# Will this change to a Trainium2 kernel pass its check?

The kernel runs 3 model parts in a row (internlm, longf, tinymoe) on the 8 cores of one Trainium2 chip. It is written with Tile and Bass and kept as a source tree under src/, which a build step joins into one file. The check builds it, runs it in the instruction-level simulator with the race detector on, and compares the outputs with a reference. The source before the change passes.

## The change

~~~diff
--- a/src/internlm/output.py
+++ b/src/internlm/output.py
@@ -29,10 +29,11 @@
 def own_far(plan, i):
     return plan.y_far[:, i * FAR_COLUMNS : (i + 1) * FAR_COLUMNS]
 def project_far(k, plan, i):
-    out = k.far.take("far", [P, FAR_COLUMNS], F32)
+    out = plan.far_sums[i] = k.far.take("far", [P, FAR_COLUMNS], F32)
     heads = [(plan.mix_all[i][:, r, g, :], plan.w_far[:, r, g, :]) for r in range(CORES) for g in range(QUERIES)]
     chain(k.nc, out[:], [(k.consts.ident[:], own_far(plan, i)), *heads])
-    copy(k.nc, "act", own_far(plan, i), out[:])
+def copy_far(k, plan, i):
+    copy(k.nc, "act", own_far(plan, i), plan.far_sums[i][:])
 def send_far(link, plan):
     pairs = [(lambda rank: plan.far[rank, :, :], plan.y_far[:]), (lambda rank: plan.first[rank, :, :], plan.y_first[:])]
     plan.landed = link.to_first([plan.far[:, :, :], plan.first[:, :, :]], pairs)
--- a/src/internlm/plan.py
+++ b/src/internlm/plan.py
@@ -64,7 +64,7 @@
         self.small = s.ring("small", [P, 4, QUERIES], F32, 4, "attn1")
         self.mix = k.area(X_OWN, Y_ALL).ring("mix", [P, QUERIES, P], BF16, TILES, "attn1-attn2")
         self.scaled, self.flipped, self.projected, self.raws, self.heads = {}, {}, {}, {}, {}
-        self.scores, self.scored, self.weighted, self.mixed = {}, {}, {}, {}
+        self.scores, self.scored, self.weighted, self.mixed, self.far_sums = {}, {}, {}, {}, {}
     def angles_of(self, i):
         part = next(n for n, tiles in enumerate(ANGLE_PARTS) if i in tiles)
         return [t[:, i - ANGLE_PARTS[part][0], :] for t in self.angles[part]]
--- a/src/schedule.py
+++ b/src/schedule.py
@@ -88,6 +88,7 @@
             "near_sum": lambda i: output1.near_sum(k, self.link, p, i),
             "heads": lambda i: output1.gather_heads(self.link, p, i),
             "far_out": lambda i: output1.project_far(k, p, i),
+            "far_copy": lambda i: output1.copy_far(k, p, i),
             "first_sum": lambda: output1.sum_rows(k, p, 0),
             "send_far": lambda: output1.send_far(self.link, p),
             "store_near": lambda *tiles: output1.store_near(k, p, tiles),
--- a/src/score.py
+++ b/src/score.py
@@ -33,6 +33,7 @@
 near_sum = step("near_sum")
 heads = step("heads")
 far_out = step("far_out")
+far_copy = step("far_copy")
 first_sum = step("first_sum")
 load_far = step("load_far")
 send_far = step("send_far")
@@ -86,28 +87,28 @@
     square(4, 1), add_squares(4), mix(3), q(4, 0), near_part(3), q(4, 1), raise_heads(4), turn(4),
 )
 CROSSING = (
-    near_sum(1), q(0, 0), near_sum(2), q(0, 1), raise_query(), near_sum(3), heads(1), heads(2), mark_sent(1), load_lift(1, 1, after=1),
+    near_sum(1), q(0, 0), near_sum(2), q(0, 1), raise_query(), near_sum(3), wake(16), mark_sent(1), load_lift(1, 1, after=1),
     load_lift(0, 1),
-    flip_heads(4), score(4), flip2(0), begin_weights(4), project2(0), flip2(1), flip_heads2(0), project2(1), flip_heads2(1), flip2(2),
-    project2(2), flip_heads2(2),
+    flip_heads(4), score(4), flip2(0), begin_weights(4), project2(0), flip2(1), flip_heads2(0), project2(1), wake(8), flip_heads2(1), flip2(2),
+    project2(2), mark(2), hold_sends(2), heads(1), flip_heads2(2), wake(6),
 )
 LONGF = (
-    near_attend(0), near_attend(1), near(0), wake(10), near_attend(2), near_attend(3), heads(3), mark_sent(2),
-    load_lift(0, 0, after=2), load_lower(0), load_small(),
-    end_weights(4), flip_weights(4), flip_rows(), mix(4), wake(8),
-    near(1), near_part(4, "act", "act"), far_out(1), near(2), near(3), near(4), wake(4), near(5), near(6), heads(4),
-    near_sum(4), turn_query(), flip_query(), weigh2(0), wake(8),
-    near(7), mark_sent(3), load_lift(2, 1, after=3), load_lift(2, 0), far_out(2), flip2(3), project2(3), weigh2(1), flip_heads2(3),
-    score(0), far_out(3), widen_gain(),
+    near_attend(0), near_attend(1), near(0), wake(16), near_attend(2), near_attend(3), heads(2), mark_sent(3),
+    load_lift(0, 0, after=3), load_lower(0), load_small(),
+    end_weights(4), flip_weights(4), flip_rows(), mix(4), wake(16),
+    near(1), near_part(4, "act", "act"), far_out(1), near(2), near(3), near(4), far_copy(1), wake(8), near(5), near(6), heads(3),
+    near_sum(4), far_out(2), wake(8),
+    near(7), heads(4), mark_sent(4), load_lift(2, 1, after=4), load_lift(2, 0), far_copy(2), turn_query(), far_out(3), far_copy(3), flip2(3),
+    project2(3), flip_query(), weigh2(0), flip_heads2(3), score(0), widen_gain(),
 )
 TINYMOE = (
-    flip3(), flip_weights2(0), mix2(0), begin_weights(0), weigh2(2), flip_weights2(1), lift(0, 0), mix2(1), end_weights(0), lift(0, 1),
-    flip_weights2(2), weigh2(3), mix2(2), lift(0, 2), flip_weights(0), lift(0, 3), flip_weights2(3), mix(0), heads(0), mix2(3), far_out(4),
-    load_own(), links(0), own(0), load_lower(1), load_lift(3),
-    load_lower(2), lift(1, 0), scales(), near_part(0), lift(1, 1), far_out(0), lift(1, 2), factors(), gate(0), lift(1, 3), gate(1),
+    flip3(), begin_weights(0), weigh2(1), flip_weights2(0), lift(0, 0), mix2(0), end_weights(0), lift(0, 1), flip_weights2(1), weigh2(2),
+    flip_weights(0), lift(0, 2), mix2(1), mix(0), heads(0), weigh2(3), lift(0, 3), flip_weights2(2), far_out(4), mix2(2), far_copy(4),
+    flip_weights2(3), mix2(3), load_own(), links(0), own(0), near_part(0), load_lower(1), load_lift(3),
+    load_lower(2), lift(1, 0), scales(), lift(1, 1), far_out(0), lift(1, 2), far_copy(0), factors(), gate(0), lift(1, 3), gate(1),
     spread_norm(0), spread_norm(1), first_sum(), lower(0), lift(2, 0), lift(2, 1), own(1), lift(2, 2), lift(2, 3), own(2), mark_sent(6),
     load_lift(4, after=6), load_lower(3), load_lower(4), gate(2), lower(1), expert(3), own_lift(0), own_lift(1), own_lift(2),
     own_lower(0), own_lower(1), own_lower(2), own(3), own_lower(3), own_lower(4), own_lower(5), own(4), links(1), send_far(),
-    store_near(1, 2, 3, 4), expert(4), own(5), store_far(), lower(4), finish(0), own(6), own(7), finish(1), finish(2),
+    store_near(1, 2, 3, 4), store_far(), expert(4), own(5), lower(4), finish(0), own(6), own(7), finish(1), finish(2),
 )
 
~~~

## Review

The change moves the copy of the far sums out of project_far into a new step and reorders the score. This look at src/schedule.py is to find out what the steps heads, mark_sent, hold_sends, wake and send_far run.

~~~text
$ cat -n src/schedule.py | sed -n '81,160p'
81	            "weigh": lambda i: attention1.weigh(k, p, i),
82	            "begin_weights": lambda i: attention1.begin_weights(k, p, i),
83	            "end_weights": lambda i: attention1.end_weights(k, p, i),
84	            "flip_weights": lambda i, *engines: attention1.flip_weights(k, p, i, engines or ("dve", "act")),
85	            "score": lambda i: attention1.score_heads(k, p, i),
86	            "mix": lambda i: attention1.mix_values(k, p, i),
87	            "near_part": lambda i, *engines: output1.near_part(k, self.link, p, i, engines or ("act", "dve")),
88	            "near_sum": lambda i: output1.near_sum(k, self.link, p, i),
89	            "heads": lambda i: output1.gather_heads(self.link, p, i),
90	            "far_out": lambda i: output1.project_far(k, p, i),
91	            "first_sum": lambda: output1.sum_rows(k, p, 0),
92	            "send_far": lambda: output1.send_far(self.link, p),
93	            "store_near": lambda *tiles: output1.store_near(k, p, tiles),
94	            "store_far": lambda: output1.store_far(k, self.link, p),
95	        }
96	    def longf(self):
97	        k, p = self.k, self.two
98	        def own_links():
99	            self.connect([t[:] for t in (p.mix_all, p.midT_all, *p.parts, self.one.near_parts[0])], 5, "own")
100	        def last_links():
101	            arrivals = (p.midT_all[:], self.three.parts[:], self.three.y_all[:], self.one.far[:, :, :], self.one.first[:, :, :])
102	            self.connect(arrivals, 4, "last")
103	        group = attention2.near_group()
104	        tile = attention2.tile_group
105	        near_steps = (
106	            lambda: near.begin_projection(k, p, self.one),
107	            lambda: near.end_projection(k, p),
108	            lambda: near.norm_mid(k, p),
109	            lambda: near.flip_mid(k, p),
110	            lambda: near.lift(k, p),
111	            lambda: near.begin_lower(k, p),
112	            lambda: near.lower(k, self.link, p),
113	            lambda: near.sum_parts(k, self.link, p),
114	        )
115	        near_attention = (
116	            lambda: attention2.score_heads(k, p, group),
117	            lambda: attention2.soften(k, p, group),
118	            lambda: attention2.flip_weights(k, p, group),
119	            lambda: (attention2.mix_values(k, p, group, p.near_mix[:]), attention2.gather_near(self.link, p)),
120	        )
121	        own_steps = (
122	            lambda: attention2.scatter_own(self.link, p),
123	            lambda: own.project(k, p),
124	            lambda: own.gather_mid(k, self.link, p),
125	            lambda: own.scatter_parts(self.link, p, 0),
126	            lambda: own.scatter_parts(self.link, p, 1),
127	            lambda: own.add(k, p),
128	            lambda: own.finish(k, p),
129	            lambda: own.send(self.link, p),
130	        )
131	        return {
132	            "mark": lambda n: k.marks.pass_by(k.nc.tensor, n),
133	            "mark_sent": lambda n: k.marks.pass_by(k.nc.gpsimd, n),
134	            "hold_sends": lambda n: k.marks.hold_sends(n),
135	            "late_consts": lambda: k.consts.late(),
136	            "wake": lambda n: keep_warm(k.nc, k.flips.take("warm", [P, P], F32)[:], k.consts.ident[:], n),
137	            "warm": lambda n, bank=0: keep_warm(k.nc, k.arena.psum("warm", [P, 512], F32, bank)[:], p.w_o[:, 0, 0:512], 2 * n),
138	            "near_consts": lambda: near.constants(k, p),
139	            "flip_rows": lambda: params2.flip_rows(k, p),
140	            "spread_norm": lambda n: own.spread_norm(k, p, n),
141	            "flip2": lambda j: tokens2.flip_tokens(k, p, self.one, j),
142	            "project2": lambda j: qkv2.project(k, p, j),
143	            "flip_heads2": lambda j: qkv2.flip_heads(k, p, j),
144	            "links": lambda n: (own_links, last_links)[n](),
145	            "load_heads": lambda: self.load(loads2.head_loads(k, p, self.pool_core)),
146	            "load_biases": lambda: self.load(loads2.bias_loads(k, p, self.core)),
147	            "load_rows": lambda: self.load(loads2.row_loads(k, p)),
148	            "load_own": lambda: loads2.load_own_rows(k, p, self.one),
149	            "weigh2": lambda j: attention2.weigh(k, p, tile(j)),
150	            "flip_weights2": lambda j: attention2.flip_weights(k, p, tile(j)),
151	            "mix2": lambda j: attention2.mix_values(k, p, tile(j), attention2.owned(p, j)),
152	            "near_attend": lambda n: near_attention[n](),
153	            "near": lambda n: near_steps[n](),
154	            "own": lambda n: own_steps[n](),
155	            "own_lift": lambda f: own.lift(k, p, f),
156	            "own_lower": lambda s: own.lower(k, p, s),
157	        }
158	    def tinymoe(self):
159	        k, p = self.k, self.three
160	        sums, hidden = {}, {}
~~~

The step functions are printed: the new score adds mark(2), hold_sends(2) and mark_sent(4). This search is to find out where marks are created, passed and held.

~~~text
$ grep -rnE 'marks|Marks|hold_sends|pass_by|keep_warm|LATER_SENDS|far_sums|y_far' src
src/score.py:59:hold_sends = step("hold_sends")
src/schedule.py:4:from src.common.pe import keep_warm
src/schedule.py:27:LATER_SENDS = 9
src/schedule.py:50:        self.connect([t[:] for t in arrivals], len(arrivals), spare=LATER_SENDS)
src/schedule.py:132:            "mark": lambda n: k.marks.pass_by(k.nc.tensor, n),
src/schedule.py:133:            "mark_sent": lambda n: k.marks.pass_by(k.nc.gpsimd, n),
src/schedule.py:134:            "hold_sends": lambda n: k.marks.hold_sends(n),
src/schedule.py:136:            "wake": lambda n: keep_warm(k.nc, k.flips.take("warm", [P, P], F32)[:], k.consts.ident[:], n),
src/schedule.py:137:            "warm": lambda n, bank=0: keep_warm(k.nc, k.arena.psum("warm", [P, 512], F32, bank)[:], p.w_o[:, 0, 0:512], 2 * n),
src/internlm/tokens.py:28:    mine = plan.y_far[:, i * FAR_COLUMNS : (i + 1) * FAR_COLUMNS]
src/internlm/output.py:30:    return plan.y_far[:, i * FAR_COLUMNS : (i + 1) * FAR_COLUMNS]
src/internlm/output.py:37:    pairs = [(lambda rank: plan.far[rank, :, :], plan.y_far[:]), (lambda rank: plan.first[rank, :, :], plan.y_first[:])]
src/internlm/output.py:47:        own = plan.y_far[:].rearrange("p (i c) -> p i c", i=TILES)
src/internlm/plan.py:40:        self.y_far = s.take("y_far", [P, TILES * FAR_COLUMNS], BF16, "load-moe")
src/common/stream.py:11:    def __init__(self, tc, marks, ring=12, soft=3):
src/common/stream.py:12:        self.tc, self.nc, self.marks, self.count = tc, tc.nc, marks, 0
src/common/stream.py:21:                    self.marks.hold(getattr(self.nc, group[0][1].queue), mark)
src/common/order.py:1:class Marks:
src/common/order.py:4:    def pass_by(self, engine, n):
src/common/order.py:9:    def hold_sends(self, n):
src/common/pe.py:13:def keep_warm(nc, out, rows, count):
src/common/program.py:3:from src.common.order import Marks
src/common/program.py:11:        self.marks = Marks(tc)
src/common/program.py:12:        self.stream = Stream(tc, self.marks)
~~~

The file src/common/program.py was named by the search as the place where Marks and Stream are built. This look is to find out the sizes and banks of the rings far, flips and parts.

~~~text
$ cat -n src/common/program.py | sed -n '1,60p'
1	from src.common.arena import END, SMALL, Area, Arena, Banks
2	from src.common.consts import Consts
3	from src.common.order import Marks
4	from src.common.stream import Stream
5	CONSTANTS_END = SMALL + 1376
6	class Program:
7	    def __init__(self, tc, ins, outs, stack):
8	        self.tc, self.nc, self.ins, self.outs = tc, tc.nc, ins, outs
9	        self.arena = Arena(tc, stack)
10	        self.consts = Consts(self.nc, Area(self.arena, SMALL, CONSTANTS_END))
11	        self.marks = Marks(tc)
12	        self.stream = Stream(tc, self.marks)
13	        self.flips = Banks(self.arena, [0, 1])
14	        self.spread = Banks(self.arena, [2, 3, 4, 5])
15	        self.pairs = Banks(self.arena, [2, 3])
16	        self.wide = Banks(self.arena, [2, 3, 4, 5], width=2)
17	        self.turns = Banks(self.arena, [5, 4])
18	        self.mixes = Banks(self.arena, [5])
19	        self.heads = Banks(self.arena, [7, 6])
20	        self.parts = Banks(self.arena, [4, 5])
21	        self.far = Banks(self.arena, [6, 7])
22	        self.near = Banks(self.arena, [2, 3])
23	        self.scores = Banks(self.arena, [4, 5, 0, 1, 0, 1, 0, 1, 0, 1])
24	        self.sums = Banks(self.arena, [6, 7])
25	        self.lifts = Banks(self.arena, [2, 3, 4, 5])
26	        self.lone = Banks(self.arena, [0])
27	        self.own = Banks(self.arena, [0, 4, 5])
28	    def area(self, start=CONSTANTS_END, end=END):
29	        return Area(self.arena, start, end)
~~~

Hazards so far: banks 6 and 7 between far_out and far_copy, a gpsimd hold that may block sends. This search is to find out who takes these banks.

~~~text
$ grep -rnE 'k\.(heads|far|sums|scores|parts|turns|mixes|own|lifts|near|flips|spread|pairs|wide|lone)\b|psum\(' src
src/tinymoe/tokens.py:10:        bank, mine = k.flips.take("flip", [P, SOURCE_STEPS // 2, TOKENS], BF16), range(b, SOURCE_STEPS, 2)
src/tinymoe/tokens.py:21:    total = k.sums.take("squares", [TOKENS, 1], F32)
src/tinymoe/tokens.py:32:    root = k.sums.take("root", [P, TOKENS], F32)
src/tinymoe/tokens.py:35:    factor = k.sums.take("factor", [P, EXPERTS, TOKENS], F32)
src/tinymoe/experts.py:5:    return [k.lifts.take("lift", [P, HIDDEN_STEPS, TOKENS], F32) for _ in range(count)]
src/tinymoe/experts.py:41:    return [k.arena.psum("down3", [TOKENS, BANK_COLUMNS], F32, bank) for bank in (1, 6, 7)][: WIDTH // BANK_COLUMNS]
src/schedule.py:136:            "wake": lambda n: keep_warm(k.nc, k.flips.take("warm", [P, P], F32)[:], k.consts.ident[:], n),
src/schedule.py:137:            "warm": lambda n, bank=0: keep_warm(k.nc, k.arena.psum("warm", [P, 512], F32, bank)[:], p.w_o[:, 0, 0:512], 2 * n),
src/internlm/tokens.py:11:        columns, bank = slice(n * size, (n + 1) * size), k.spread.take("gain", [P, size], F32)
src/internlm/tokens.py:34:        bank = k.flips.take("flip", [P, HALF, P], BF16)
src/internlm/output.py:11:        bank = (k.parts if i else k.far).take("share", [P, READ // 2], F32)
src/internlm/output.py:21:        bank = k.flips.take("sums", [P, READ // 2], F32)[spot, :]
src/internlm/output.py:32:    out = k.far.take("far", [P, FAR_COLUMNS], F32)
src/internlm/attention.py:8:    ring = (k.pairs if i else k.parts) if i < BANK_TILES else k.wide
src/internlm/attention.py:33:        bank = (k.flips if count == TILES else k.turns).take("turn", [P, count, P], BF16)
src/internlm/attention.py:38:    out = (k.sums if i == TILES - 1 else k.mixes).take("mix", [HEAD, QUERIES, P], F32)
src/internlm/qkv.py:11:    plan.projected[i] = k.heads.take("qkv", [P, QKV], F32)
src/internlm/qkv.py:42:    bank = k.flips.take("flip", [P, len(heads), P], BF16)
src/common/arena.py:33:    def psum(self, name, shape, dtype, bank):
src/common/arena.py:55:        return self.arena.psum(name, shape, dtype, bank)
src/longf/params.py:8:    bank = k.flips.take("flip", [P, BLOCKS, 8], BF16)
src/longf/tokens.py:9:    bank = k.flips.take("flip", [P, STEPS, P], BF16)
src/longf/near.py:21:    return [k.near.take(name, [count, HALF], F32) for _ in range(2)]
src/longf/near.py:41:        bank = k.flips.take("flip", [P, STEPS // 2, NEAR], BF16)
src/longf/near.py:48:    bank = k.sums.take("near_hidden", [P, HIDDEN_STEPS, NEAR], F32)
src/longf/own.py:10:    out = k.lone.take("out2", [P, HALF], F32)
src/longf/own.py:19:    bank = k.lone.take("flip", [P, BLOCKS, P], BF16)
src/longf/own.py:28:    out = k.sums.take("spread", [P, HALF], F32)
src/longf/own.py:34:    bank = k.own.take("hidden2", [P, TOKENS], F32)
src/longf/own.py:38:    bank = k.own.take("down2", [P, TOKENS], F32)
src/longf/own.py:53:    bank = k.lone.take("rows", [P, BLOCKS, P], F32)
src/longf/attention.py:23:    out = k.scores.take("score2", [group.count, width], F32)
src/longf/attention.py:44:        bank = k.flips.take("flip", [P, len(group.keys), group.count], BF16)
src/longf/attention.py:51:    sums = k.sums.take("mix2", [P, group.count], F32)
src/longf/qkv.py:7:    out = k.sums.take("qkv2", [P, QKV], F32)
src/longf/qkv.py:12:    bank = k.flips.take("flip", [P, 2, P], BF16)
~~~

The search listed takers of banks 6 and 7: rings heads, far and sums, plus down3, so overlap handling decides. This search is to find out which pages in docs/ describe offset tiles, overlapping placement, tile_critical, collectives and stream.

~~~text
$ grep -rnE 'offset=|overlap|tile_critical|shared_outs|stream=|release|program order|priority' docs
(library or docs, not printed)
~~~

The tinymoe steps are registered in src/schedule.py past line 160, not yet printed. This look is to find out which functions flip3, scales, factors and expert call.

~~~text
$ cat -n src/schedule.py | sed -n '158,215p'
158	    def tinymoe(self):
159	        k, p = self.k, self.three
160	        sums, hidden = {}, {}
161	        def lift(x, *quarters):
162	            for quarter in quarters or range(4):
163	                experts3.lift(k, p, x, quarter, sums.setdefault(x, []))
164	        def gate(x):
165	            hidden[x] = experts3.gate(k, p, x, sums[x])
166	        pipeline = Pipeline(k.tc)
167	        def step(x):
168	            hidden[x] = pipeline.step(k, p, x, hidden[x - 1], self.sums)
169	        def lower(x):
170	            if x == 0:
171	                self.sums = experts3.output_banks(k)
172	            experts3.lower(k, p, x, hidden[x], self.sums)
173	        last_steps = (
174	            lambda: (output3.partial(k, p, self.sums), output3.scatter(self.link, p)),
175	            lambda: output3.finish(k, self.link, p),
176	            lambda: self.link.collect(
177	                [self.two.landed, p.landed],
178	                lambda: (own.store_output(k, self.two), output3.store(k, p)),
179	                ENGINE.SP,
180	                ENGINE.Activation,
181	            ),
182	        )
183	        return {
184	            "load_small": lambda: self.load(loads3.small_loads(k, p)),
185	            "load_lift": lambda x, *which: self.load(loads3.lift_loads(k, p, x, which or (0, 1))),
186	            "load_lower": lambda x: self.load(loads3.lower_loads(k, p, x)),
187	            "widen_gain": lambda: k.nc.scalar.copy(p.gain[:], p.gain_raw[:]),
188	            "flip3": lambda: tokens3.flip_tokens(k, p, self.two),
189	            "scales": lambda: tokens3.scales(k, p),
190	            "factors": lambda: tokens3.factors(k, p),
191	            "lift": lift,
192	            "gate": gate,
193	            "lower": lower,
194	            "expert": step,
195	            "finish": lambda n: last_steps[n](),
196	        }
197	def run(tc, ins, outs, stack):
198	    with tc.manual_schedule():
199	        s = Schedule(Program(tc, ins, outs, stack))
200	        s.begin()
201	        for steps in (score.INTERNLM, score.CROSSING, score.LONGF, score.TINYMOE):
202	            s.play(steps)
203	        s.links.close()
~~~

The ring search showed k.sums at src/longf/attention.py line 51 and k.scores at line 23. This look is to find out how often mix_values and weigh take banks and which tiles they read and write.

~~~text
$ cat -n src/longf/attention.py | sed -n '1,75p'
1	from dataclasses import dataclass
2	from src.common.evac import copy
3	from src.common.pe import chain, flip
4	from src.common.softmax import softmax
5	from src.common.types import BF16, CORES, F32, P
6	from src.longf.config import HEAD, HEADS, NEAR, NEAR_TILES, SCALE, TILES
7	@dataclass(frozen=True)
8	class Group:
9	    queries: slice
10	    count: int
11	    keys: range
12	def near_group():
13	    return Group(slice(1, 2 * NEAR, 2), NEAR, range(NEAR_TILES))
14	def tile_group(j):
15	    return Group(slice(j * P, (j + 1) * P), P, range(max(0, j - 1), min(TILES, j + 2)))
16	def masks(k, plan, group):
17	    if group.count == NEAR:
18	        return [(0, plan.near_mask)]
19	    own = group.queries.start // P
20	    return [(n * P, k.consts.since if key < own else k.consts.upto) for n, key in enumerate(group.keys) if key != own]
21	def score(k, plan, group, h):
22	    width = len(group.keys) * P
23	    out = k.scores.take("score2", [group.count, width], F32)
24	    mine = slice(h * HEAD, (h + 1) * HEAD)
25	    keys = plan.qkT[mine, 1, group.keys[0] * P : (group.keys[-1] + 1) * P]
26	    k.nc.tensor.matmul(out[:], lhsT=plan.qkT[mine, 0, group.queries], rhs=keys, start=True, stop=False)
27	    adds = masks(k, plan, group)
28	    for last, (at, mask) in enumerate(adds, 1):
29	        pair = (k.consts.ident[: group.count, : group.count], mask[:])
30	        chain(k.nc, out[:, at : at + mask.shape[-1]], [pair], start=False, stop=last == len(adds))
31	    return out
32	def score_heads(k, plan, group):
33	    plan.scored[group] = [score(k, plan, group, h)[:] for h in range(HEADS)]
34	def soften(k, plan, group):
35	    tiles = plan.weighted[group] = [plan.weights.take() for _ in range(HEADS)]
36	    flat = [t[: group.count].rearrange("t j r -> t (j r)")[:, : len(group.keys) * P] for t in tiles]
37	    softmax(k.nc, flat, plan.scored[group], SCALE, plan.small.take()[: group.count])
38	def weigh(k, plan, group):
39	    score_heads(k, plan, group)
40	    soften(k, plan, group)
41	def flip_weights(k, plan, group):
42	    turned = []
43	    for h, engine in enumerate(("dve", "act")):
44	        bank = k.flips.take("flip", [P, len(group.keys), group.count], BF16)
45	        weights = plan.weighted[group][h]
46	        flip(k.nc, bank, [weights[: group.count, n, :] for n in range(len(group.keys))], k.consts.ident)
47	        turned.append(plan.weightsT.take())
48	        copy(k.nc, engine, turned[h][:, : len(group.keys), : group.count], bank[:])
49	    plan.weighted[group] = turned
50	def mix_values(k, plan, group, out):
51	    sums = k.sums.take("mix2", [P, group.count], F32)
52	    for h in range(HEADS):
53	        at = 2 * HEADS * HEAD + h * HEAD
54	        turned = plan.weighted[group][h]
55	        pairs = [(plan.qkv[:, key, at : at + HEAD], turned[:, n, : group.count]) for n, key in enumerate(group.keys)]
56	        chain(k.nc, sums[h * HEAD : (h + 1) * HEAD, :], pairs)
57	    copy(k.nc, "act", out, sums[:] if group.count == NEAR else sums[:].rearrange("e (s t) -> e s t", s=CORES))
58	def owned(plan, j):
59	    return plan.mix[:].rearrange("e (s j t) -> e s j t", s=CORES, j=TILES)[:, :, j, :]
60	def gather_near(link, plan):
61	    link.gather(plan.near_mix_all[:], plan.near_mix[:], "R e t -> S e R t")
62	def scatter_own(link, plan):
63	    link.scatter(plan.mix_all[:], plan.mix[:], "R e (S t) -> S e R t")
~~~

mix_values takes one bank per call. The docs search pointed to the Tile page, 02-tile.md, section on tile offsets. This look is to find out what a write on an earlier tile's bytes waits for.

~~~text
$ cat -n docs/trainium-docs/programming-models/02-tile.md | sed -n '46,66p'
(library or docs, not printed)
~~~

02-tile.md lines 46 to 50 showed, for tiles placed with offset=, that the first write to a tile waits for the last use of the tiles written before it on its bytes. The parity of the sums ring rests on each taker being called once per step. This look at src/longf/near.py is to find out which function holds the near_hidden take of line 48 and whether it is in a loop.

~~~text
$ cat -n src/longf/near.py | sed -n '17,76p'
17	    keep(nc, plan.near_mask[:], 1, ALU.is_ge, WINDOW - 1, -2, MASKED)
18	    keep(nc, plan.near_mask[:], -1, ALU.is_ge, WINDOW + 1, 2, MASKED)
19	    k.consts.spread_owners(plan.near_owners[:])
20	def half_tiles(k, name, count=NEAR):
21	    return [k.near.take(name, [count, HALF], F32) for _ in range(2)]
22	def wide_chain(k, out, pairs, start, stop, halves=(0, 1)):
23	    for h in halves:
24	        chain(k.nc, out[h][:], [(lhsT, rhs[:, HALVES[h]]) for lhsT, rhs in pairs], start=start, stop=stop)
25	def begin_projection(k, plan, before):
26	    out = plan.near_out = half_tiles(k, "near_out")
27	    bias = (k.consts.row(ROW_O, ROWS, NEAR), plan.rows[:])
28	    wide_chain(k, out, [bias, *((pick[:], rows_of(before, n)) for n, pick in enumerate(plan.picks))], True, False)
29	def end_projection(k, plan):
30	    wide_chain(k, plan.near_out, [(plan.near_mix_all[:, r, :], plan.w_o[:, r, :]) for r in range(WORKERS)], False, True)
31	def norm_rows(k, plan, out, sums):
32	    count, halves = out.shape[0], [t[:] for t in sums]
33	    scratch = plan.scratch.take()[:count]
34	    row_stats(k.nc, scratch[:, 12:14], halves, scratch[:, 0:12])
35	    standardize(k.nc, [out[:, half] for half in HALVES], halves, scratch[:, 12:14], EPS, scratch[:, 14:17], k.consts.half[:count, :])
36	def norm_mid(k, plan):
37	    plan.near_mid = plan.near_wide.take()
38	    norm_rows(k, plan, plan.near_mid[:], plan.near_out)
39	def flip_mid(k, plan):
40	    for h, engine in enumerate(("act", "dve")):
41	        bank = k.flips.take("flip", [P, STEPS // 2, NEAR], BF16)
42	        flip(k.nc, bank, cut(plan.near_mid[:, HALVES[h]]), k.consts.ident)
43	        for n in range(STEPS // 2):
44	            s = h * STEPS // 2 + n
45	            gain, bias = norm_of(plan, "a", s)
46	            scale_and_shift(k.nc, engine, plan.near_midT[:, s, :], bank[:, n, :], gain, bias)
47	def lift(k, plan):
48	    bank = k.sums.take("near_hidden", [P, HIDDEN_STEPS, NEAR], F32)
49	    ones = k.consts.ident[0:HIDDEN_STEPS, 0:HIDDEN_STEPS].unsqueeze(2).to_broadcast([HIDDEN_STEPS, HIDDEN_STEPS, NEAR])
50	    k.nc.tensor.matmul(bank[:], lhsT=plan.b_up[:], rhs=ones, start=True, stop=False)
51	    for f in range(HIDDEN_STEPS):
52	        pairs = [(plan.w_up[:, s, f * P : (f + 1) * P], plan.near_midT[:, s, :]) for s in range(STEPS)]
53	        chain(k.nc, bank[:, f, :], pairs, start=False, stop=f == HIDDEN_STEPS - 1)
54	    k.nc.scalar.activation(plan.near_hidden[:], bank[:], FN.Gelu_apprx_tanh)
55	def begin_lower(k, plan):
56	    out = plan.near_down = half_tiles(k, "near_down")
57	    wide_chain(k, out, [(k.consts.row(ROW_DOWN, ROWS, NEAR, k.consts.eighth), plan.rows[:])], True, False)
58	    for s in range(STEPS):
59	        h, n = divmod(s, STEPS // 2)
60	        chain(k.nc, out[h][:, n * P : (n + 1) * P], [(plan.near_midT[:, s, :], k.consts.eighth[:])], start=False, stop=False)
61	def lower(k, link, plan):
62	    pairs = [(plan.near_hidden[:, f, :], plan.w_down[:, f, :]) for f in range(HIDDEN_STEPS)]
63	    part = plan.near_wide.take()
64	    for h, engine in enumerate(("act", "dve")):
65	        wide_chain(k, plan.near_down, pairs, False, True, [h])
66	        copy(k.nc, engine, part[:, HALVES[h]], plan.near_down[h][:])
67	    rows.scatter(link, plan.near_parts[:], part[:])
68	def sum_parts(k, link, plan):
69	    out = half_tiles(k, "near_sum", NEAR_OWN)
70	    wide_chain(k, out, [(plan.near_owners[:], plan.near_parts[:])], True, True)
71	    norm_rows(k, plan, plan.near_rows[:], out)
72	    rows.gather(link, plan.near_out_rows[:], plan.near_rows[:])
~~~

The ring search showed k.sums at src/internlm/attention.py line 38 under the condition i equal to TILES minus 1. This look is to find out that function's takes.

~~~text
$ cat -n src/internlm/attention.py | sed -n '1,50p'
1	from src.common.evac import copy
2	from src.common.pe import chain, flip
3	from src.common.softmax import exponents, normalize
4	from src.common.types import BF16, F32, P
5	from src.internlm.config import HEAD, QUERIES, SCALE, TILES
6	BANK_TILES = 4
7	def score(k, plan, i, g):
8	    ring = (k.pairs if i else k.parts) if i < BANK_TILES else k.wide
9	    out = ring.take("score", [P, i + 1, P], F32)
10	    query, keys = plan.qkT[:, i, g, :], plan.qkT[:, :, QUERIES, :]
11	    for first in range(0, i + 1, BANK_TILES):
12	        last = min(first + BANK_TILES, i + 1)
13	        k.nc.tensor.matmul(out[:, first:last, :], lhsT=query, rhs=keys[:, first:last, :], start=True, stop=last <= i)
14	    chain(k.nc, out[:, i, :], [(k.consts.ident[:], k.consts.upto[:])], start=False)
15	    return out
16	def score_heads(k, plan, i):
17	    plan.scores[i] = [score(k, plan, i, g)[:].rearrange("t j r -> t (j r)") for g in range(QUERIES)]
18	def begin_weights(k, plan, i):
19	    tiles = plan.weighted[i] = [plan.weights.take() for _ in range(QUERIES)]
20	    flat = [t[:].rearrange("t j r -> t (j r)")[:, : (i + 1) * P] for t in tiles]
21	    plan.scored[i] = flat, plan.small.take()[:]
22	    exponents(k.nc, flat, plan.scores[i], SCALE, plan.scored[i][1])
23	def end_weights(k, plan, i):
24	    normalize(k.nc, *plan.scored[i])
25	def weigh(k, plan, i):
26	    score_heads(k, plan, i)
27	    begin_weights(k, plan, i)
28	    end_weights(k, plan, i)
29	def flip_weights(k, plan, i, engines=("dve", "act")):
30	    count = i + 1
31	    turned = plan.weightsT.take()
32	    for g, engine in enumerate(engines):
33	        bank = (k.flips if count == TILES else k.turns).take("turn", [P, count, P], BF16)
34	        flip(k.nc, bank, [plan.weighted[i][g][:, j, :] for j in range(count)], k.consts.ident)
35	        copy(k.nc, engine, turned[:, :count, g, :], bank[:])
36	    plan.weighted[i] = turned
37	def mix_values(k, plan, i):
38	    out = (k.sums if i == TILES - 1 else k.mixes).take("mix", [HEAD, QUERIES, P], F32)
39	    chain(k.nc, out[:], [(plan.v[:, j, :], plan.weighted[i][:, j]) for j in range(i + 1)])
40	    plan.mixed[i] = plan.mix.take()
41	    copy(k.nc, "act", plan.mixed[i][:], out[:])
~~~

run in src/schedule.py plays the steps under manual_schedule. This search is to find out where manual schedule order and detected deadlocks are described.

~~~text
$ grep -rnE 'manual_schedule|Manual schedule|Deadlock detected' docs/trainium-docs/programming-models/02-tile.md
(library or docs, not printed)
~~~

The mix function in src/internlm/attention.py depends on TILES, imported from src/internlm/config.py, whose value was not printed. This look is to find out its value, since mix(4) takes from sums for TILES equal to 5.

~~~text
$ cat -n src/internlm/config.py | sed -n '1,34p'
1	from src.common.consts import ROWS
2	TOKENS = 640
3	WIDTH = 2048
4	TILES = TOKENS // 128
5	EPS = 1e-6
6	SCALE = 0.088388348
7	HEAD = 128
8	QUERIES = 2
9	STEPS = WIDTH // 128
10	TURNED = QUERIES + 1
11	QKV = (QUERIES + 2) * HEAD
12	WEIGHTS = (("w_q", QUERIES * HEAD), ("w_k", HEAD), ("w_v", HEAD))
13	CHUNKS = 2
14	ANGLE_PARTS = (range(1), range(1, TILES))
15	READ = 768
16	FAR_COLUMNS = (WIDTH - READ) // 8
17	OWN = (TILES - 1) * ROWS
18	SPOT = 32
~~~

TOKENS is 640, so TILES is 5 and mix(4) takes from sums; 02-tile.md states that in a manual_schedule region without engines= each engine issues its instructions as written, and that this order must be able to run; the deadlock it names there is that of an instruction in need of a pool slot that nothing but its own engine's later work would free. Both far(4) and mix2(2) come out on bank 7. Does the check report a deadlock?

## Verdict

1. The change splits project_far (output.py 31-35): far_copy now empties the bank later, and the score is reordered.
2. Before, the copy followed its chain at once, so no taker of bank 6 or 7 came between. Now the score alone guards that gap.
3. far is Banks [6, 7] (program.py 21). near_part uses it only for tile 0 (output.py 11), later. Thus far_out(1), (2), (3), (4) take 6, 7, 6, 7.
4. sums is Banks [6, 7] (program.py 24). New order: project2(0), (1), (2) take 6, 7, 6; near_attend(3) 7; mix(4) 6 (TILES is 5); near(4) 7; project2(3) 6; mix2(0) 7; mix2(1) 6; mix2(2) 7.
5. Gap of tile 1: far on 6, near_hidden on 7; closed. Gap of tile 2: near(7) uses banks 2, 3; closed. Tile 3: no gap. Tile 0: lift uses banks 2-5; closed.
6. Gap of tile 4: far_out(4), mix2(2), far_copy(4), both on bank 7. The PE chain of mix2(2) waits for far(4)'s last use, far_copy(4) on act. The act copy of mix2(2) (longf/attention.py 57) waits for that chain and stands ahead of far_copy(4), since manual_schedule (schedule.py 198) keeps written order. This is a cycle; the build refuses it.
7. mark(2) precedes hold_sends(2). What the moved load_lift steps overwrite, and the other rings of the reordered steps, were not read: open, but weighed below step 6.

Forecast: deadlock.

## The check

~~~text
tile_stack_internlm_longf_tinymoe.py: 40 modules, 1580 lines
E   concourse.bass_interp.DeadlockException: Deadlock detected!
E   Tile mix2_336_1884 (needed by I-1885, InstMatmult from src/common/pe.py:6) is waiting for a slot of tag 'mix2_336' (without tag= or offset=, a tile's tag is its name) of pool 'banks' (bufs=1); live tiles on the bytes of that tag's free slots: far_335_1866.
E   If tiles on the same bytes must be live at the same time, give one of them other bytes, for example with offset= or a larger ring window.
Core 0 deadlocked waiting for tile slot mix2_336_1884 (space=PSUM, bytes=262144, tag=Some("mix2_336_banks_100")) in I-1885
(cores stuck: [0]; every core's waits and its program are in check.log)
1 failed
~~~

## Finding the cause

The build stopped on mix2 waiting for the bytes of far_335, as bank 7 predicted. Since mix(0) now stands before lift(0, 3), this look at src/tinymoe/experts.py is to find out which banks lift holds between quarters and when gate empties them.

~~~text
$ cat -n src/tinymoe/experts.py | sed -n '1,60p'
1	from src.common.pe import chain
2	from src.common.types import ALU, F32, FN, P
3	from src.tinymoe.config import BANK_COLUMNS, EXPERTS, HIDDEN_STEPS, SOURCE_WIDTH, STEPS, TOKENS, WIDTH
4	def lift_banks(k, count=2):
5	    return [k.lifts.take("lift", [P, HIDDEN_STEPS, TOKENS], F32) for _ in range(count)]
6	def lift_matrix(k, plan, w, bank, steps):
7	    for f in steps:
8	        last = chain(k.nc, bank[:, f, :], [(w[:, s, f * P : (f + 1) * P], plan.hT[:, s, :]) for s in range(STEPS)])
9	    return last
10	def lift(k, plan, x, quarter, sums):
11	    which, half = divmod(quarter, 2)
12	    if half == 0:
13	        sums += lift_banks(k, 1)
14	    lift_matrix(k, plan, (plan.gate, plan.up)[which][x], sums[which], (2 * half, 2 * half + 1))
15	def gate(k, plan, x, sums):
16	    nc = k.nc
17	    gated, lifted, hidden = plan.gated.take(), plan.lifted.take(), plan.hidden.take()
18	    wide = [P, HIDDEN_STEPS, TOKENS]
19	    nc.vector.tensor_tensor(gated[:], sums[0][:], plan.root[:].unsqueeze(1).to_broadcast(wide), ALU.mult)
20	    nc.scalar.activation(gated[:], gated[:], FN.Silu)
21	    nc.vector.tensor_tensor(lifted[:], sums[1][:], plan.factor[:, x, :].unsqueeze(1).to_broadcast(wide), ALU.mult)
22	    nc.vector.tensor_tensor(hidden[:], gated[:], lifted[:], ALU.mult)
23	    return hidden
24	def lower(k, plan, x, hidden, sums):
25	    if x == EXPERTS - 1:
26	        for c, bank in enumerate(sums):
27	            residual(k, plan, c, bank)
28	    for c, bank in enumerate(sums):
29	        for f in range(HIDDEN_STEPS):
30	            columns = plan.down[x][:, f, c * BANK_COLUMNS : (c + 1) * BANK_COLUMNS]
31	            first, last = (x, f) == (0, 0), (x, f) == (EXPERTS - 1, HIDDEN_STEPS - 1)
32	            end = k.nc.tensor.matmul(bank[:], lhsT=hidden[:, f, :], rhs=columns, start=first, stop=last, skip_group_check=True)
33	    return end
34	def residual(k, plan, c, bank):
35	    for at in range(0, BANK_COLUMNS, 2 * P):
36	        s = (c * BANK_COLUMNS + at) // (2 * P) % (SOURCE_WIDTH // (2 * P))
37	        for b in range(2):
38	            out = bank[:, at + b : at + 2 * P : 2]
39	            k.nc.tensor.matmul(out, lhsT=plan.yT[:, 2 * s + b, :], rhs=k.consts.eighth[:], start=False, stop=False, skip_group_check=True)
40	def output_banks(k):
41	    return [k.arena.psum("down3", [TOKENS, BANK_COLUMNS], F32, bank) for bank in (1, 6, 7)][: WIDTH // BANK_COLUMNS]
~~~

The patch is to reorder far_out(4) around mix2(2) on the changed score. This search is to find out the exact line in src/score.py that now holds far_out(4) and far_copy(4), and the lines of the other far steps.

~~~text
$ grep -rnE 'far_out\(|far_copy\(|mix2\(' src/score.py
99:    near(1), near_part(4, "act", "act"), far_out(1), near(2), near(3), near(4), far_copy(1), wake(8), near(5), near(6), heads(3),
100:    near_sum(4), far_out(2), wake(8),
101:    near(7), heads(4), mark_sent(4), load_lift(2, 1, after=4), load_lift(2, 0), far_copy(2), turn_query(), far_out(3), far_copy(3), flip2(3),
105:    flip3(), begin_weights(0), weigh2(1), flip_weights2(0), lift(0, 0), mix2(0), end_weights(0), lift(0, 1), flip_weights2(1), weigh2(2),
106:    flip_weights(0), lift(0, 2), mix2(1), mix(0), heads(0), weigh2(3), lift(0, 3), flip_weights2(2), far_out(4), mix2(2), far_copy(4),
107:    flip_weights2(3), mix2(3), load_own(), links(0), own(0), near_part(0), load_lower(1), load_lift(3),
108:    load_lower(2), lift(1, 0), scales(), lift(1, 1), far_out(0), lift(1, 2), far_copy(0), factors(), gate(0), lift(1, 3), gate(1),
~~~

The message names I-1885 and far_335_1866. This search of check.log is to find out which waits the build prints for the Activation and PE engines around far_335 and mix2_336.

~~~text
$ grep -rnE 'far_335|mix2_336|waiting|Deadlock' check.log
2:Core 0, ins I-1886, InstMatmult from src/common/pe.py:6 deadlocked waiting for instruction I-1885, InstMatmult from src/common/pe.py:6 to start in instruction I-1886
3:Core 0, ins I-1887, InstMatmult from src/common/pe.py:6 deadlocked waiting for instruction I-1886, InstMatmult from src/common/pe.py:6 to start in instruction I-1887
4:Core 0, ins I-1888, InstMatmult from src/common/pe.py:6 deadlocked waiting for instruction I-1887, InstMatmult from src/common/pe.py:6 to start in instruction I-1888
5:Core 0, ins I-1889, InstMatmult from src/common/pe.py:6 deadlocked waiting for instruction I-1887, InstMatmult from src/common/pe.py:6 to start in instruction I-1889
6:Core 0, ins I-1889, InstMatmult from src/common/pe.py:6 deadlocked waiting for instruction I-1888, InstMatmult from src/common/pe.py:6 to start in instruction I-1889
7:Core 0, ins I-1890, InstMatmult from src/common/pe.py:6 deadlocked waiting for instruction I-1887, InstMatmult from src/common/pe.py:6 to start in instruction I-1890
8:Core 0, ins I-1890, InstMatmult from src/common/pe.py:6 deadlocked waiting for instruction I-1889, InstMatmult from src/common/pe.py:6 to start in instruction I-1890
9:Core 0, ins I-1891, InstTensorCopy from src/common/evac.py:4 deadlocked waiting for instruction I-1887, InstMatmult from src/common/pe.py:6 to complete in instruction I-1891
10:Core 0, ins I-1891, InstTensorCopy from src/common/evac.py:4 deadlocked waiting for instruction I-1890, InstMatmult from src/common/pe.py:6 to complete in instruction I-1891
11:Core 0, ins I-1892, InstTensorCopy from src/common/evac.py:4 deadlocked waiting for instruction I-1891, InstTensorCopy from src/common/evac.py:4 to start in instruction I-1892
12:Core 0, ins I-1894, InstMatmult from src/common/pe.py:10 deadlocked waiting for instruction I-1890, InstMatmult from src/common/pe.py:6 to start in instruction I-1894
13:Core 0, ins I-1895, InstMatmult from src/common/pe.py:10 deadlocked waiting for instruction I-1894, InstMatmult from src/common/pe.py:10 to start in instruction I-1895
14:Core 0, ins I-1897, InstTensorCopy from src/common/evac.py:6 deadlocked waiting for instruction I-1894, InstMatmult from src/common/pe.py:10 to complete in instruction I-1897
15:Core 0, ins I-1897, InstTensorCopy from src/common/evac.py:6 deadlocked waiting for instruction I-1895, InstMatmult from src/common/pe.py:10 to complete in instruction I-1897
16:Core 0, ins I-1899, InstMatmult from src/common/pe.py:10 deadlocked waiting for instruction I-1895, InstMatmult from src/common/pe.py:10 to start in instruction I-1899
17:Core 0, ins I-1900, InstMatmult from src/common/pe.py:10 deadlocked waiting for instruction I-1899, InstMatmult from src/common/pe.py:10 to start in instruction I-1900
18:Core 0, ins I-1902, InstTensorCopy from src/common/evac.py:4 deadlocked waiting for instruction I-1900, InstMatmult from src/common/pe.py:10 to complete in instruction I-1902
[cut]
~~~

experts.py showed lift taking one bank on quarters 0 and 2; the turn gives banks 2 and 3 for expert 0, so mix(0) on bank 5 is clear of them. check.log shows the far copy waiting for the mix2 copy. Does the check pass with mix2(2) ahead of far_out(4)?

The build stops at I-1885, the first matmul of mix2_336, which needs the PSUM bytes still held by far_335. far_335 is the tile of far_out(4): far turns 6, 7, 6, 7, so it lies on bank 7. mix2(2) is the tenth take of sums, also bank 7. check.log lines 9 and 11 show two sides of the circle: I-1891, the act copy of mix2_336, waits for its matmuls, and I-1892, the far copy that would free bank 7, waits for I-1891 to start, because manual_schedule keeps the written order on the engine. The matmuls in turn wait for I-1892. The change set this off in src/score.py line 106 by writing far_out(4), mix2(2), far_copy(4).

~~~diff
--- a/src/score.py
+++ b/src/score.py
@@ -103,8 +103,8 @@
 )
 TINYMOE = (
     flip3(), begin_weights(0), weigh2(1), flip_weights2(0), lift(0, 0), mix2(0), end_weights(0), lift(0, 1), flip_weights2(1), weigh2(2),
-    flip_weights(0), lift(0, 2), mix2(1), mix(0), heads(0), weigh2(3), lift(0, 3), flip_weights2(2), far_out(4), mix2(2), far_copy(4),
-    flip_weights2(3), mix2(3), load_own(), links(0), own(0), near_part(0), load_lower(1), load_lift(3),
+    flip_weights(0), lift(0, 2), mix2(1), mix(0), heads(0), weigh2(3), lift(0, 3), flip_weights2(2), mix2(2), far_out(4),
+    flip_weights2(3), far_copy(4), mix2(3), load_own(), links(0), own(0), near_part(0), load_lower(1), load_lift(3),
     load_lower(2), lift(1, 0), scales(), lift(1, 1), far_out(0), lift(1, 2), far_copy(0), factors(), gate(0), lift(1, 3), gate(1),
     spread_norm(0), spread_norm(1), first_sum(), lower(0), lift(2, 0), lift(2, 1), own(1), lift(2, 2), lift(2, 3), own(2), mark_sent(6),
     load_lift(4, after=6), load_lower(3), load_lower(4), gate(2), lower(1), expert(3), own_lift(0), own_lift(1), own_lift(2),
~~~

The build likely orders all tiles: far_out(4) takes bank 7 after mix2(2) is emptied, flip_weights2(3) uses banks 0 and 1, and mix2(3) takes bank 6. The check likely passes; the moved marks and loads, not fully read, are the remaining risk.

~~~text
tile_stack_internlm_longf_tinymoe.py: 40 modules, 1580 lines
Relative error of output 0 in the simulator: 3.739e-03
Relative error of output 1 in the simulator: 7.063e-03
Relative error of output 2 in the simulator: 8.037e-03
1 passed
~~~

## Why

In src/score.py the change wrote far_out(4), mix2(2), far_copy(4). Counting the turns of the rings far and sums in src/common/program.py puts the tiles of far_out(4) and mix2(2) both on PSUM bank 7. The first matmul of mix2(2), I-1885, needed the bytes on which far_335 was still live. The copy that would free them, I-1892, stood behind the mix2 copy I-1891 on the Activation engine, and I-1891 waited for the matmuls. The failed build names far_335 and mix2_336; check.log prints both copies' waits. The patch put mix2(2) before far_out(4) and flip_weights2(3), on banks 0 and 1, ahead of far_copy(4), and the check passed.

To carry away: the build stopped where mix2(2) stood on the far tile's bank between far_out(4) and its copy, and the check passed where no other tile of that bank was written between chain and copy.

Read before the verdict: src/schedule.py:81-160, src/common/program.py:1-60, src/schedule.py:158-215, src/longf/attention.py:1-75, docs/trainium-docs/programming-models/02-tile.md:46-66, src/longf/near.py:17-76, src/internlm/attention.py:1-50, src/internlm/config.py:1-34.
